# Will this change to a Trainium2 kernel pass its check?

The kernel runs 3 model parts in a row (gemma, jetmoe, whisper) on the 8 cores of one Trainium2 chip. It is written with Tile and Bass and kept as a source tree under src/, which a build step joins into one file. The check builds it, runs it in the instruction-level simulator with the race detector on, and compares the outputs with a reference. The source before the change passes.

## The change

~~~diff
--- a/src/whisper/body.py
+++ b/src/whisper/body.py
@@ -74,13 +74,12 @@
     k.vn = k.tile("w_out", "vn", [128, NF, 320])
     k.late = late_weights(k)
     order = """
-        row_tables late_constants K11 T20 T21 load_middle:0 M0 own K20 residual1 norms K30 load_middle:1
-        T40 K31 fold_cq
+        row_tables late_constants K11 T20 T21 M0 own K20 residual1 load_middle:0 norms K30 K31 load_middle:1 T40 fold_cq
     """
     play_units(k, order)
     k.bg.loads += k.late
     order = """
-        T41 M2 spread_cq K40 swap_k:0:4 T50 T51 K41 cross_q K50- K51- M4- v_bias- swap_cq q_tiles settle swap_k:4:6
+        T41 M2 spread_cq K40 swap_k:0:4 T50 T51 cross_q K41 K50- swap_cq K51- M4- v_bias- q_tiles settle swap_k:4:6
     """
     play_units(k, order)
     k.kv_banks[:] = KV_BANKS[1]
~~~

## Review

The diff moves units in two order strings of src/whisper/body.py. This read asks how play_units turns the order into calls.

~~~text
$ cat -n src/whisper/body.py | sed -n '1,80p'
1	from src.common.exchange import open_exchange
2	from src.common.hw import F32
3	from src.common.order import play
4	from src.common.products import keep_warm
5	from src.common.vectors import feature_columns
6	from src.whisper.columns import residual, residual_columns
7	from src.whisper.config import NF, NK
8	from src.whisper.cross_attn import (
9	    co_projection, cross_mix, cross_norm, cross_out, cross_scores, cross_softmax, cross_spread, cross_transpose,
10	    gather_cmix,
11	)
12	from src.whisper.cross_kv import kv_units, swap_k, swap_v
13	from src.whisper.cross_q import cross_q, cross_q_tiles, cross_qc_tile, fold_cq, spread_cq, swap_cq
14	from src.whisper.loads import first_loads, first_vectors, late_weights, next_loads, small_loads
15	from src.whisper.mlp import exchange_partials, final_residual, fold_up, gather_output, mlp, reduce_columns
16	from src.whisper.plan import KV_BANKS
17	from src.whisper.self_attn import (
18	    evacuate_qk, evacuate_v, gather_mixC, gather_mixO, ln1_normalize, ln1_transpose, o_projection, project_qkv,
19	    self_mix, self_mix_transpose, self_scores, self_softmax, self_transposes, self_transposes_c, swap_c,
20	)
21	from src.whisper.vectors import constants, late_constants, mask, more_constants, qkv_bias, row_tables
22	SENDS = 20
23	def play_units(k, order):
24	    play(k, order, STAGES, background=k.bg)
25	def first_residual(k):
26	    k.res1 = residual(k, k.xb, 4, 0, "x1")
27	    o_projection(k, lambda: play_units(k, "K21 T30"), lambda: play_units(k, "T31"))
28	def second_residual(k):
29	    k.res2 = residual(k, k.x1f, 5, 2, "x2", more=6)
30	def load_middle(k, n):
31	    k.stream.behind(k.middle_loads[n], k.bg.last)
32	def settle_units(k):
33	    k.bg.settle()
34	STAGES = dict(
35	    warm=keep_warm, more_constants=more_constants, row_tables=row_tables, late_constants=late_constants,
36	    load_next=next_loads, swap_c=swap_c, project=project_qkv, take_v=evacuate_v, turn=self_transposes, turn_c=self_transposes_c,
37	    scores=self_scores, softmax=self_softmax, turn_p=self_mix_transpose, mix=self_mix, gather_O=gather_mixO,
38	    gather_C=gather_mixC, residual1=first_residual, residual2=second_residual, load_middle=load_middle,
39	    settle=settle_units, fold_cq=fold_cq, spread_cq=spread_cq, cross_q=cross_q, swap_cq=swap_cq, swap_k=swap_k,
40	    q_tiles=cross_q_tiles, qc_tile=cross_qc_tile, swap_v=swap_v, cross_scores=cross_scores,
41	    cross_softmax=cross_softmax, norm=cross_norm, turn_cross=cross_transpose, spread_norm=cross_spread,
42	)
43	def first_stages(k):
44	    first_vectors(k)
45	    small_loads(k)
46	def connect(k):
47	    received = k.received_tiles()
48	    k.ex = open_exchange(k, received, SENDS, 1, "b", patient=False)
49	    k.seen = [t for t in received if t is not k.OUT]
50	def self_attention(k, finish):
51	    k.nc.scalar.preload_act_table_set("natural_log_exp_and_others")
52	    k.lnA, out = feature_columns(k, "tokens", k.rowsA, "lnA", "lnA", F32, NK)
53	    ln1_normalize(k)
54	    out()
55	    keep_warm(k, 5, 4)
56	    ln1_transpose(k)
57	    finish()
58	    keep_warm(k, 2, 4)
59	    constants(k)
60	    qkv_bias(k)
61	    out = residual_columns(k)
62	    project_qkv(k, 0)
63	    project_qkv(k, 1)
64	    out()
65	    more_constants(k)
66	    evacuate_qk(k)
67	    order = """
68	        swap_c project:2 turn T00 T01 scores:0 scores:1 take_v k_bias K00a K01a warm:2:0 softmax:0 softmax:1
69	        turn_p:0:1 warm:1:0 mix:0:1 gather_O K00b turn_c load_next T10 scores:2 T11 softmax:2 K01b K10 turn_p:2
70	        warm:1:4 mix:2 gather_C
71	    """
72	    play_units(k, order)
73	def keys(k):
74	    k.vn = k.tile("w_out", "vn", [128, NF, 320])
75	    k.late = late_weights(k)
76	    order = """
77	        row_tables late_constants K11 T20 T21 load_middle:0 M0 own K20 residual1 norms K30 load_middle:1
78	        T40 K31 fold_cq
79	    """
80	    play_units(k, order)
~~~

The body imports kv_units, swap_k and swap_v from src/whisper/cross_kv.py, which the reordered K, T and M units likely come from. This read asks what these units are, which banks they take and which state they leave behind.

~~~text
$ cat -n src/whisper/cross_kv.py | sed -n '1,80p'
1	from src.common.hw import ACT, ALU, BF16, DVE, F32, P, ts
2	from src.common.order import Background
3	from src.common.products import accumulate, combine, take, take_shifted, transpose_all
4	from src.common.vectors import feature_blocks
5	from src.whisper.config import HF, NF, NK
6	from src.whisper.plan import KV_BANKS
7	from src.whisper.vectors import vector_units
8	def frames(f):
9	    return slice(P * f, P * f + P)
10	def transposes(k, f, half):
11	    def unit():
12	        ps = k.psum("memT", [P, 5, P], BF16, half)
13	        mem = feature_blocks(k.mem[f][:], NK)[:, ts(half, 5), :]
14	        last = transpose_all(k.nc, k.c.ident[:], [(ps[:, a, :], mem[:, a, :]) for a in range(5)])
15	        dst = k.memT[:, 5 * half : 5 * half + 5, frames(f)]
16	        return last, lambda: take(k.nc, (DVE, ACT)[half], dst, ps[:])
17	    return unit
18	def k_heads(k, f, n, bank):
19	    cell = {}
20	    dst, bias = k.kn[:, HF * n + P * f : HF * n + P * f + P], k.b_ckf[:, n : n + 1]
21	    cols = slice(192 * n, 192 * n + 128)
22	    def multiply(half):
23	        pairs = [(k.w_ck[half][:, a, cols], k.memT[:, 5 * half + a, frames(f)]) for a in range(5)]
24	        return accumulate(k.nc, cell["ps"][:], pairs, start=half == 0, stop=half == 1)
25	    def first():
26	        cell["ps"] = k.psum(bank(), [P, P])
27	        return multiply(0), None
28	    def second():
29	        last, ps = multiply(1), cell["ps"]
30	        return last, lambda: take_shifted(k.nc, (DVE, ACT)[n], dst, ps[:], bias)
31	    def whole():
32	        first()
33	        return second()
34	    return first, second, whole
35	def k_middle(k, f, bank):
36	    def unit():
37	        ps = k.psum(bank(), [P, P])
38	        for a in range(NK):
39	            for b in range(2):
40	                k.nc.tensor.matmul(
41	                    ps[64 * b : 64 * b + 64, :], lhsT=k.w_ck[a // 5][:, a % 5, 128:192],
42	                    rhs=k.memT[:, a, frames(f + b)], start=a == 0, stop=a == NK - 1,
43	                )
44	        def out():
45	            for b in range(2):
46	                rows = slice(64 * b, 64 * b + 64)
47	                take_shifted(k.nc, ACT, k.kco[0:64, frames(f + b)], ps[rows, :], k.b_ckf[rows, 2:3])
48	        return None, out
49	    return unit
50	def v_frames(k, f, bank):
51	    cell = {}
52	    def multiply(half):
53	        pairs = [(k.memT[:, a, frames(f)], k.w_cv[a // 5][:, a % 5, :]) for a in range(5 * half, 5 * half + 5)]
54	        return accumulate(k.nc, cell["ps"][:], pairs, start=half == 0, stop=half == 1)
55	    def first():
56	        cell["ps"] = k.psum(bank(), [P, 320])
57	        return multiply(0), None
58	    def second():
59	        last, ps = multiply(1), cell["ps"]
60	        return last, lambda: combine(k.nc, k.vn[:, f, :], ps[:], k.b_cvb[:], ALU.add)
61	    return first, second
62	def kv_units(k):
63	    k.kco = k.tile("vectors", "kco", [P, HF])
64	    k.b_ckf = k.tile("vectors", "b_ckf", [P, 3], F32)
65	    k.kv_banks = list(KV_BANKS[0])
66	    def bank():
67	        k.kv_banks.append(k.kv_banks.pop(0))
68	        return k.kv_banks[-1]
69	    units = dict(zip(("k_bias", "norms", "own", "v_bias"), vector_units(k, bank)))
70	    for f in range(NF):
71	        v = v_frames(k, f, bank)
72	        for n in range(2):
73	            units[f"T{f}{n}"] = transposes(k, f, n)
74	            for part, unit in zip(("a", "b", ""), k_heads(k, f, n, bank)):
75	                units[f"K{f}{n}{part}"] = unit
76	            units[f"V{f}{n}"] = v[n]
77	        if f % 2 == 0:
78	            units[f"M{f}"] = k_middle(k, f, bank)
79	    return Background(k.stream, units, reads)
80	def reads(name):
~~~

The body imports fold_cq, spread_cq, cross_q and swap_cq from src/whisper/cross_q.py, and the change moves cross_q ahead of K41 and swap_cq ahead of K51. This read asks which tiles and banks these functions read and write.

~~~text
$ cat -n src/whisper/cross_q.py | sed -n '1,80p'
1	import concourse.bass as bass
2	from src.common.hw import ACT, DVE, F32
3	from src.common.products import accumulate, product, scaled_sum, take, turned
4	from src.common.vectors import split_high_low
5	from src.whisper.columns import token_stats
6	from src.whisper.config import CW, NA, NB, NK, T, TC
7	def fold_cq(k):
8	    nc = k.nc
9	    rows = k.psum("cq_rows", [2, CW])
10	    pairs = [(k.lnB[:, a, 0:2], k.w_cq[:, a, :]) for a in range(NK)] + [(k.second[:], k.b_cq[:])]
11	    accumulate(nc, rows[:], pairs)
12	    full = k.tile("tokens", "cqrows", [2, CW], F32)
13	    take(nc, DVE, full[:], rows[:])
14	    k.cq_rows = k.tile("tokens", "cqrows_hilo", [2, 2, CW])
15	    split_high_low(nc, [k.cq_rows[:, n, :] for n in range(2)], full[:])
16	    k.row_of = k.tile("tokens", "row_of", [2, 2, T])
17	    for n in range(2):
18	        take(nc, DVE, k.row_of[:, n, :], k.c.ident[0:2, n : n + 1].broadcast_to([2, T]))
19	def spread_cq(k):
20	    ps = k.psum("cq_spread", [T, 2, CW])
21	    for n in range(2):
22	        accumulate(k.nc, ps[:, n, :], [(k.row_of[:, n, :], k.cq_rows[:, part, :]) for part in range(2)])
23	    k.cq_gb = k.tile("tokens", "cq_gb", [T, 2, CW], F32)
24	    take(k.nc, ACT, k.cq_gb[:], ps[:])
25	def cross_q(k):
26	    ps = k.psum("cq", [T, CW])
27	    accumulate(k.nc, ps[:], [(k.X1[:, a, :], k.w_cq[:, a, :]) for a in range(NK)])
28	    minus_mean, rstd = token_stats(k, k.ST1, "ln2")
29	    tmp = k.tile("tokens", "cq_tmp", [T, CW], F32)
30	    scaled_sum(k.nc, tmp[:], k.cq_gb[:, 0, :], minus_mean, ps[:])
31	    k.cq = k.tile("tokens", "cq", [T, CW])
32	    scaled_sum(k.nc, k.cq[:], tmp[:], rstd, k.cq_gb[:, 1, :])
33	def swap_cq(k):
34	    def moves(parity):
35	        at = (128, 0)[parity]
36	        half = slice(32 * parity, 32 * parity + 32)
37	        return [(flip, [(k.cqc[:, half], k.cq[:, at : at + 32])]) for flip in (1, 0)]
38	    k.ex.pair(moves)
39	def cross_q_tiles(k):
40	    pt = turned(k, "cqT", [k.cq[:, bass.ds(k.o_at, 128)]])[:, 0, :]
41	    for tile, n, tokens in ((k.QA, NA, slice(0, NA)), (k.QB, NB, slice(NA, T))):
42	        for h in range(2):
43	            p = slice(64 * h, 64 * h + 64)
44	            take(k.nc, DVE, tile[p, n * h : n * h + n], pt[p, tokens])
45	def cross_qc_tile(k):
46	    ptc = k.psum("cqcT", [64, TC])
47	    product(k.nc, ptc[:], k.cqc[:], k.c.ident[:T, bass.ds(k.t_at, TC)])
48	    take(k.nc, DVE, k.QC[0:64, 2 * NB : 120], ptc[:])
~~~

The order strings go to play in src/common/order.py with k.bg as background. This read asks how names, suffixes such as a trailing minus sign and background work are treated there.

~~~text
$ cat -n src/common/order.py | sed -n '1,80p'
1	def run(steps, count=None):
2	    while count is None or count > 0:
3	        try:
4	            next(steps)
5	        except StopIteration:
6	            return
7	        if count is not None:
8	            count -= 1
9	def play(k, order, stages, steps=(), background=None):
10	    for word in order.split():
11	        name, *args = word.rstrip("*-").split(":")
12	        if name in steps:
13	            run(steps[name], None if word.endswith("*") else 1)
14	        elif background is not None and name in background.units:
15	            background.unit(name, load=not word.endswith("-"))
16	        else:
17	            stages[name](k, *(int(arg) if arg.isdigit() else arg for arg in args))
18	class Background:
19	    def __init__(self, stream, units, reads):
20	        self.stream, self.units, self.reads = stream, units, reads
21	        self.evacuate, self.pending, self.last = None, None, None
22	        self.loads, self.rate = [], 1
23	    def unit(self, name, load=True):
24	        assert self.pending not in self.reads(name), (self.pending, name)
25	        last, evacuate = self.units.pop(name)()
26	        self.settle()
27	        self.evacuate, self.pending, self.last = evacuate, name, last or self.last
28	        if self.loads and load:
29	            self.stream.behind(self.loads[: self.rate], self.last)
30	            del self.loads[: self.rate]
31	    def settle(self):
32	        if self.evacuate:
33	            self.evacuate()
34	        self.evacuate, self.pending = None, None
~~~

This read asks how the psum banks and SBUF regions of src/whisper/plan.py are shared and by which uses.

~~~text
$ cat -n src/whisper/plan.py | sed -n '1,80p'
1	from src.common.arena import SLOT, area
2	REGIONS = dict(
3	    frames=area("D3"),
4	    memT=area("H0"),
5	    w_cv=area("D2", SLOT, 6400),
6	    frames_last=area("D0", 4768, SLOT),
7	    w_v=area("D2", 0, 3840),
8	    more=area("D2", 3840, 4352),
9	    vectors=area("F", 0, 11264),
10	    w_cq=area("H2", 19520, 3200),
11	    w_out=area("H1"),
12	    w_down=area("C", 0, 12800),
13	    probs=area("D1"),
14	    far=area("F G", 13920, 10656),
15	    near=area("A B", 0, 5120),
16	    tokens=area("H2", 0, 19520),
17	    x1=area("C", 12800, 5184),
18	    x2=area("D0", 4768 + SLOT, 5472),
19	)
20	BANKS = dict(
21	    lnA=5, hT=7, hT_act=5, b_qkv=2, x_columns=3, qk=6, v=7, qkT=5, qkcT=7, scores=(6, 5, 7), pT=6, mix=5,
22	    x_new=(5, 6), gram=7,
23	    memT=(0, 1), cq_rows=0, cq_spread=5, cq=7, cqT=7, cqcT=5,
24	    cross_scores=(0, 3), cross_pT=(0, 1, 3, 4), norm=0, cross_mix=(2, 5),
25	    up_rows=4, up=(0, 1, 2, 3, 4), down=(7, 5, 0), token_row=6, x_rows=7, reduced=4,
26	)
27	KV_BANKS = ([2, 3, 4], [6, 7])
~~~

plan.py line 23 gives memT banks 0 and 1 and cq_rows bank 0. Hazard one: in the change T40 is still pending when fold_cq takes bank 0. The import on line 1 names src/common/arena.py; this read asks what it does with the previous tile of the bank, and when.

~~~text
$ cat -n src/common/arena.py | sed -n '1,80p'
1	from math import prod
2	from src.common.hw import BANK, BF16, BYTES, F32
3	SBUF_BYTES = 212832
4	GRAIN = 32
5	SLOT = 8192
6	AREAS = dict(
7	    constants=2080,
8	    A=4576,
9	    B=3840,
10	    C=17984,
11	    D0=18432,
12	    D1=18432,
13	    D2=18432,
14	    D3=18432,
15	    E=9216,
16	    F=18432,
17	    G=9216,
18	    H0=24576,
19	    H1=24576,
20	    H2=24576,
21	)
22	def area(names, at=0, size=None):
23	    order, names = list(AREAS), names.split()
24	    first = order.index(names[0])
25	    assert order[first : first + len(names)] == names, names
26	    whole = sum(AREAS[name] for name in names)
27	    size = whole - at if size is None else size
28	    assert at + size <= whole, (names, at, size)
29	    return sum(AREAS[name] for name in order[:first]) + at, size
30	assert sum(AREAS.values()) <= SBUF_BYTES
31	class Arena:
32	    def __init__(self, sbuf, psum):
33	        self.sbuf, self.psum = sbuf, psum
34	        self.live = []
35	        self.held = {}
36	        self.banks = 0
37	    def place(self, owner, lo, hi, name, shape, dtype):
38	        for a, b, other, tile in self.live:
39	            assert hi <= a or b <= lo, f"{owner} {name} [{lo}, {hi}) would land on {other} {tile} [{a}, {b})"
40	        self.live.append((lo, hi, owner, name))
41	        return self.sbuf.tile(list(shape), dtype, name=f"{owner[0]}_{name}", offset=lo)
42	    def release(self, owner):
43	        self.live = [one for one in self.live if one[2] != owner]
44	    def bank(self, bank, shape, dtype, name):
45	        n = -(-prod(shape[1:]) * BYTES[dtype] // BANK)
46	        taken = self.held.keys() & set(range(bank, bank + n))
47	        assert not taken, f"{name} on banks {taken}, which {self.held} hold"
48	        self.banks += 1
49	        return self.psum.tile(list(shape), dtype, name=f"{name}_{self.banks}", offset=bank * BANK)
50	class Map:
51	    def __init__(self, arena, layer, regions, banks=()):
52	        self.arena, self.layer, self.regions, self.banks = arena, layer, regions, dict(banks)
53	        self.used = dict.fromkeys(regions, 0)
54	    def tile(self, region, name, shape, dtype=BF16):
55	        (base, size), at = self.regions[region], self.used[region]
56	        n = (prod(shape[1:]) * BYTES[dtype] + GRAIN - 1) // GRAIN * GRAIN
57	        assert at + n <= size, f"{self.layer} {region} is full at {name}: {at} + {n} > {size}"
58	        self.used[region] = at + n
59	        return self.arena.place((self.layer, region), base + at, base + at + n, name, shape, dtype)
60	    def free(self, *regions):
61	        for region in regions:
62	            self.used[region] = 0
63	            self.arena.release((self.layer, region))
64	    def close(self):
65	        self.free(*self.regions)
66	        self.let_go()
67	    def hold(self, banks, shape, dtype=F32):
68	        tiles = [self.arena.bank(bank, shape, dtype, f"{self.layer}_held") for bank in banks]
69	        self.arena.held |= dict.fromkeys(banks, self.layer)
70	        return tiles
71	    def let_go(self, *banks):
72	        for bank in banks or [bank for bank, layer in self.arena.held.items() if layer == self.layer]:
73	            del self.arena.held[bank]
74	    def bank(self, use, shape, dtype=F32, turn=0):
75	        banks = self.banks[use] if isinstance(use, str) else use
76	        bank = banks if isinstance(banks, int) else banks[turn % len(banks)]
77	        return self.arena.bank(bank, shape, dtype, f"{self.layer}_{use if isinstance(use, str) else 'bank'}")
~~~

Arena.bank calls psum.tile with a fixed offset and asserts only against held banks, so memT and cq_rows may both name bank 0 without an assertion. The rule for a tile placed at a fixed offset over an older tile is still unread. This grep asks where docs/ describes offset tiles and psum_pool.

~~~text
$ grep -rnE 'offset=|psum_pool|sbuf_pool|overlap' docs
(library or docs, not printed)
~~~

The grep pointed to docs/trainium-docs/programming-models/02-tile.md lines 48 to 65, which hold the rule for overlapping offset tiles. This read asks which accesses the first write of such a tile waits for, and what the later reading of a covered tile leads to.

~~~text
$ cat -n docs/trainium-docs/programming-models/02-tile.md | sed -n '44,72p'
(library or docs, not printed)
~~~

Lines 48 to 64 of 02-tile.md say the first write of an offset tile waits for the last use of tiles written earlier on its bytes. If T40's DVE read must stand after fold_cq's DVE read in emission order, a cycle arises, unless the scheduler reorders. The scheduling mode of the kernel decides whether instructions keep their emission order on an engine. This grep asks where src/ sets manual_schedule, a priority, or a similar order.

~~~text
$ grep -rnE 'manual_schedule|priority|in_order|program_order|schedule' src
src/main.py:4:from src.schedule import schedule
src/main.py:11:        schedule(Program(tc, ins, outs, sbuf, psum))
src/schedule.py:18:def schedule(program):
src/schedule.py:19:    with program.tc.manual_schedule():
src/schedule.py:45:    with program.tc.manual_schedule():
~~~

src/schedule.py lines 19 and 45 open tc.manual_schedule, both without an engine list. This grep asks where the docs state what manual_schedule does to the order of instructions on one engine and to waits on another's reader.

~~~text
$ grep -rnE manual_schedule docs/trainium-docs/programming-models/02-tile.md
(library or docs, not printed)
~~~

The grep pointed to 02-tile.md lines 176 to 194; inside a manual_schedule region without an engine list every engine follows the written order, while Tile adds the data waits. This read asks what the page says about a written order that contradicts those waits.

~~~text
$ cat -n docs/trainium-docs/programming-models/02-tile.md | sed -n '180,216p'
(library or docs, not printed)
~~~

Line 206 of 02-tile.md asks for a written order that can run, and says that the compile ends in a deadlock where the pool slot for an instruction is freed only by one written later on the same engine. This read asks whether keys(k), which emits T40 and fold_cq, runs within a manual_schedule region of src/schedule.py.

~~~text
$ cat -n src/schedule.py | sed -n '1,60p'
1	from src.common.hw import N_BANKS, P, POOL
2	from src.common.order import run
3	from src.gemma import body as gemma_body
4	from src.gemma.config import NT
5	from src.gemma.down import keep_own, store as store_rows
6	from src.gemma.layer import Gemma
7	from src.jetmoe import body as jetmoe_body
8	from src.jetmoe.combine import collect, store as store_moe
9	from src.jetmoe.config import AHEAD, D as MOE_WIDTH, LAST, TB
10	from src.jetmoe.dispatch import spare_columns
11	from src.jetmoe.layer import Jetmoe
12	from src.jetmoe.loads import load_gates, load_shared, load_shared_down
13	from src.jetmoe.plan import KEPT, LATE, LATE_BANKS
14	from src.jetmoe.route import route
15	from src.whisper import body as whisper_body
16	from src.whisper.config import D as TEXT_WIDTH, T as TEXT_TOKENS
17	from src.whisper.layer import Whisper
18	def schedule(program):
19	    with program.tc.manual_schedule():
20	        gemma = Gemma(program, program.outs[0])
21	        gemma_body.prologue(gemma)
22	        gemma_body.attention(gemma)
23	        moe = Jetmoe(program, program.outs[1], gemma.own_rows)
24	        gemma_body.projection_and_norm(gemma)
25	        gemma_body.first_units(gemma)
26	        load_gates(moe)
27	        load_shared(moe)
28	        feed(moe, range(4, 9))
29	        routing = route(moe)
30	        gemma_body.other_units(gemma, beside_units(moe, routing))
31	        gemma_body.output(gemma, beside_output(gemma, moe, routing))
32	        jetmoe_body.last_tile(moe)
33	        store_rows(gemma, NT - 1)
34	        gemma.ex_out.settle()
35	        gemma.free("late", "rows", "sums", "pair", "parts", "x1_own")
36	        jetmoe_body.connect(moe, [P, TEXT_WIDTH])
37	        jetmoe_body.shared_expert(moe)
38	        moe.free("ws")
39	        keep_own(gemma)
40	        feed(moe, (9, 10), [i for i in range(9, len(moe.ring.pieces)) if i != 11])
41	        gemma.free("next")
42	        moe.routed_tiles()
43	    jetmoe_body.routed_expert(moe)
44	    text = Whisper(program, program.outs[2], moe.following[0:TEXT_TOKENS, :])
45	    with program.tc.manual_schedule():
46	        jetmoe_body.down_and_sums(moe, lambda: whisper_body.first_stages(text))
47	        gemma.map.close()
48	        moe.map.let_go(*(bank for bank in range(N_BANKS) if bank not in LATE_BANKS))
49	        moe.free(*(region for region in moe.map.regions if region not in (*LATE, *KEPT)))
50	        whisper_body.token_path(
51	            text, moe.handed, lambda: jetmoe_body.finish_last(moe),
52	            [lambda: collect(moe, AHEAD), lambda: collect(moe, (LAST,))],
53	            [lambda: store_moe(moe, AHEAD), lambda: store_moe(moe, (LAST,))],
54	        )
55	def feed(moe, slots, pieces=None, after=None):
56	    moe.slots(*slots)
57	    moe.ring.feed(f"ring{slots[0]}", pieces or slots, after)
58	def beside_units(moe, routing):
59	    def between(n):
60	        if n == NT:
~~~

src/schedule.py line 45 puts token_path in manual_schedule, so T40 and fold_cq share PE and DVE in written order. The question left for the check is whether the bank 0 cycle of T40 and fold_cq stops the build.

## Verdict

1. The change writes K30 K31 load_middle:1 T40 fold_cq instead of T40 K31 fold_cq, delays load_middle:0, and moves cross_q and swap_cq.
2. Background.unit (order.py 24-27) calls the named unit, which emits its matmuls or transposes, then emits the pending unit's evacuation. fold_cq is a stage and settles nothing.
3. plan.py 23 puts memT half 0 and cq_rows both on bank 0. Before, K31's call emitted T40's DVE take ahead of fold_cq.
4. Now T40 is pending when fold_cq takes bank 0. Its take is emitted when T41 runs, in the next order string. 02-tile.md line 48: the first write of cq_rows waits for the last use of T40's tile, which is that take. manual_schedule (schedule.py 45) keeps written order on each engine. DVE has fold_cq's take of cq_rows ahead of T40's take, and it needs the PE matmuls that wait for T40's take: a cycle. arena.py 44-49 asserts only against held banks, so it does not reject this tile first.
5. T51 pending at cross_q holds bank 1, cq holds bank 7: no clash.
6. Line 206 of 02-tile.md asks for a written order that can run; this one cannot, so the compile likely stops with a deadlock.

Forecast: deadlock.

## The check

~~~text
tile_stack_gemma_jetmoe_whisper_b.py: 50 modules, 3230 lines
E   concourse.bass_interp.DeadlockException: Deadlock detected!
E   Tile whisper_cq_rows_160_9577 (needed by I-9578, InstMatmult from src/common/products.py:6) is waiting for a slot of tag 'offset=0 bytes=2048 bufs=1 align_bytes=32' of pool 'psum' (bufs=1); all of that tag's slots are held by whisper_memT_159_9570.
E   If the tiles on a line above must be live at the same time, raise bufs= for their tag or give some of them another tag.
E   If tiles on the same bytes must be live at the same time, give one of them other bytes, for example with offset= or a larger ring window.
Core 0 deadlocked waiting for tile slot whisper_cq_rows_160_9577 (space=PSUM, bytes=262144, tag=Some("offset=0 bytes=2048 bufs=1 align_bytes=32_psum_98")) in I-9578
(cores stuck: [0]; every core's waits and its program are in check.log)
1 failed
~~~

## Finding the cause

The build stopped with a deadlock on cq_rows_160, which waits for bank 0 held by memT_159. This patch is to find out whether emitting T40's evacuation before fold_cq lets the changed kernel pass.

The message names whisper_cq_rows_160, needed by the matmul of products.py line 6, waiting for the slot at offset 0 of pool psum, held by whisper_memT_159. plan.py line 23 gives bank 0 to both uses. The changed first order string in body.py puts T40 directly before fold_cq. Background.unit (order.py lines 24-27) emits T40's transposes but leaves its DVE take pending; fold_cq is a stage and settles nothing, so its matmuls and its own DVE take are written first. T40's take is written when T41 in the next string settles it. manual_schedule (schedule.py line 45) keeps DVE in written order, so T40's take stands behind fold_cq's take, which needs the matmuls that wait for T40's take. Formerly K31 stood between and settled T40.

~~~diff
--- a/src/whisper/body.py
+++ b/src/whisper/body.py
@@ -74,7 +74,7 @@
     k.vn = k.tile("w_out", "vn", [128, NF, 320])
     k.late = late_weights(k)
     order = """
-        row_tables late_constants K11 T20 T21 M0 own K20 residual1 load_middle:0 norms K30 K31 load_middle:1 T40 fold_cq
+        row_tables late_constants K11 T20 T21 M0 own K20 residual1 load_middle:0 norms K30 K31 load_middle:1 T40 settle fold_cq
     """
     play_units(k, order)
     k.bg.loads += k.late
~~~

The build likely gets past cq_rows_160, because T40's take is now written before fold_cq's matmuls and frees bank 0. No other cycle was found in the lines read, so the check likely passes on all 8 cores, with matching outputs.

~~~text
tile_stack_gemma_jetmoe_whisper_b.py: 50 modules, 3230 lines
Relative error of output 0 in the simulator: 8.000e-03
Relative error of output 1 in the simulator: 9.049e-03
Relative error of output 2 in the simulator: 1.021e-02
1 passed
~~~

## Why

In the changed src/whisper/body.py, T40 stands directly before fold_cq. Background.unit in order.py leaves T40's DVE take of memT pending, and fold_cq settles nothing. In plan.py this memT half and cq_rows share bank 0, so fold_cq's matmuls wait for T40's take. That take is written at T41, behind fold_cq's own DVE take, which needs those matmuls: a cycle, since inside a manual_schedule region without engines= every engine issues in written order (02-tile.md). The build stopped with cq_rows_160 waiting for the slot held by memT_159; with only settle added before fold_cq, the check passed.

In these runs, fold_cq directly after the still pending T40 failed, while both passing orders wrote T40's take before fold_cq, through K31 in the source before the change and through settle in the patched version.

Read before the verdict: src/whisper/body.py:1-80, src/whisper/cross_kv.py:1-80, src/whisper/cross_q.py:1-80, src/common/order.py:1-80, src/whisper/plan.py:1-80, src/common/arena.py:1-80, docs/trainium-docs/programming-models/02-tile.md:44-72, docs/trainium-docs/programming-models/02-tile.md:180-216, src/schedule.py:1-60.
